# Will this change to a Trainium2 kernel pass its check?

The kernel runs 3 model parts in a row (loftr, citri, dsdec) on the 8 cores of one Trainium2 chip. It is written with Tile and Bass and kept as a source tree under src/, which a build step joins into one file. The check builds it, runs it in the instruction-level simulator with the race detector on, and compares the outputs with a reference. The source before the change passes.

## The change

~~~diff
--- a/src/common/stream.py
+++ b/src/common/stream.py
@@ -1,4 +1,4 @@
-RING = 4
+RING = 2
 class Stream:
     def __init__(self, k):
         self.k, self.next = k, 0
@@ -17,6 +17,7 @@
                 done.setdefault((sem, count[sem.name]), []).append(k[slot][:])
     def pause(self, landing):
         sync = self.k.nc.sync
+        return
         sync.keepalive_nop([sync.lower_ap(self.k[landing][:])])
     def group(self, name, engine, loads):
         k, done = self.k, {}
--- a/src/dsdec/run.py
+++ b/src/dsdec/run.py
@@ -3,7 +3,7 @@
 from src.common.names import ACT
 from src.common.sync import Section
 from src.dsdec import absorb, cache, context, ffn, fresh, merge, project, scores
-PIECES = range(10, 15)
+PIECES = range(13, 15)
 LATS = " ".join(f"lat{b}" for b in range(6))
 def turn_cache(k, name, numbers, engines=("act", "dve")):
     with Section(k, name, **cache.touched(numbers, engines)) as s:
@@ -16,15 +16,14 @@
         absorb.fill(k, s, *names)
 def query(k):
     with Section(k, "dsdec_query",
-                 pe="ones land_hsum parts w_sq mean16 squeezed w_ex sqT ident hT1 w_qd0 w_qd1 w_kv qn ukT qnT qr lat4 "
+                 pe="ones land_hsum parts w_sq mean16 squeezed w_ex sqT ident hT1 w_qd0 w_qd1 w_kv qn ukT qnT qr lat5 rot "
                     "b0 b1 b2 b3 b4 b5 b6 b7",
-                 act="vecs2 squeezed gate xdT sqT qnT msg_q latT b1 b2 b5 b6",
+                 act="vecs2 squeezed gate xdT sqT qnT msg_q latT rotT b1 b2 b5 b6",
                  dve="parts mean vecs2 mean16 gate gls y48 x48 xdT hT1 small qn kvs turns qc qs qr msg_q b0 b1 b3 b4 b7",
                  pool="small half") as s:
         last, gate = pool.run(k, s)
         s.early(last, "w_down0 w_down1 w_down2 w_down3")
-        cache.piece(k, s, 9, "act", bank=2)
-        warm.spin(k, 3, bank=5)
+        cache.piece(k, s, 12, "act", cache.piece(k, s, 11, "act", bank=2), bank=2)
         absorb.run(k, s, *project.run(k, s, finish.kept(k, s, gate)))
 def wait_for_queries(k):
     lists = cache.touched(PIECES)
@@ -35,8 +34,7 @@
         warm.prime(k, s, ACT.Exp)
         merge.residual(k, s)
         s.early(finish.own(k, s, gate), "y1")
-        warm.spin(k, 8, bank=cache.SPIN)
-        cache.pieces(k, s, PIECES, spins=1)
+        cache.pieces(k, s, PIECES, spins=3)
 def score(k):
     with Section(k, "dsdec_score", pe="ones q32 qd latT rotT new newT rotn rotnT ident b0 b1 b2 b3",
                  act="land_q land_k junk q32 qd p small b2", pool="small half",
--- a/src/loftr/run.py
+++ b/src/loftr/run.py
@@ -27,7 +27,7 @@
         query.run(k, s)
 def middle(k):
     with Section(k, "loftr_middle",
-                 pe="land_state ident sx qT mixa mixb mixT xa xb pick bias x2na x2nb h2T hidT xT_lo xT_hi un lat3 lat4 ones vec_rows2 "
+                 pe="land_state ident sx qT mixa mixb mixT xa xb pick bias x2na x2nb h2T hidT xT_lo xT_hi un lat4 lat5 ones vec_rows2 "
                     "b0 b1 b2 b3 b4 b5 b6 b7",
                  act="primed half sx mixT x2a x2b vecs h2T hidT xT_hi edges cstat un hTc vecs2 latT b0 b1 b2 b3 b4 b5 b6 b7",
                  dve="sx inv mixa mixb mixT stats statsb stat_a stat_b x2na x2nb vecs h2T x2a x2b ident taps diag_a xT_lo edges "
@@ -39,8 +39,8 @@
         def piece(*numbers, bank=None):
             for i in numbers:
                 pieces.append(cache.piece(k, s, i, "act", pieces[-1] if pieces else (), bank))
-        mixed = mix.run(k, s, state_in, lambda *read: (attn_out.start(k, *state_in, *read), piece(6), warm.spin(k, 2, bank=6)))
-        h2, x2 = attn_out.run(k, s, mixed, lambda: (warm.spin(k, 3, bank=6), piece(7), warm.spin(k, 3, bank=6)))
+        mixed = mix.run(k, s, state_in, lambda *read: (attn_out.start(k, *state_in, *read), piece(8), warm.spin(k, 2, bank=6)))
+        h2, x2 = attn_out.run(k, s, mixed, lambda: (warm.spin(k, 3, bank=6), piece(9), warm.spin(k, 3, bank=6)))
         hidden = mlp.up(k, s, h2)
         diag = taps.by_dve(k, s, 0)
         mlp.biases(k, x2)
@@ -59,7 +59,7 @@
         last = conv.convolve(k, s, 3)
         s.early(last, "diag_b")
         warm.spin(k, 3, bank=4)
-        piece(8, bank=5)
+        piece(10, bank=5)
         warm.spin(k, 3, bank=4)
         conv.turned(k, s, *conv.normed(k, s, first, last))
         for mark in (turned, y["b", 1]):
--- a/src/schedule.py
+++ b/src/schedule.py
@@ -27,7 +27,7 @@
     k.stream.group("vectors_early", nc.scalar, vectors.rows(k, "vec_rows", vectors.EARLY))
     k.stream.group("taps", nc.scalar, vectors.taps(k))
     k.stream.group("bias_early", nc.scalar, vectors.bias_rows(k, range(4)))
-    k.stream.run("stream_loftr", loftr_load.weights(k, "w_k", "w_v", "w_q", "w_o") + dsdec_load.cache(k)[0:3])
+    k.stream.run("stream_loftr", loftr_load.weights(k, "w_k", "w_v", "w_q", "w_o") + dsdec_load.cache(k)[0:4])
     k.stream.group("vectors_late", nc.sync, vectors.rows(k, "vec_rows2", vectors.LATE) + vectors.bias_rows(k, range(4, 8)))
     k.stream.group("tables", nc.sync, consts.rest(k, table) + dsdec_load.constants(k))
     loftr_load.fills(k)
@@ -53,11 +53,11 @@
     k.stream.pause("land_state")
     up, down = loftr_load.weights(k, "w_mup", "w_mdown")
     lat = dsdec_load.cache(k)
-    k.stream.run("stream_loftr2", [lat[3], up, down, *lat[4:]])
+    k.stream.run("stream_loftr2", [up, down, *lat[4:]])
     k.stream.run("stream_citri", citri_load.weights(k))
     loftr.queries(k)
     taps.by_pool(k, 1)
-    dsdec.turn_cache(k, "cache_a", range(0, 6))
+    dsdec.turn_cache(k, "cache_a", range(0, 8))
     loftr.middle(k)
     rows_from_first(k, 2, k["x48"][:, :, :].rearrange("p c t -> p (c t)"), k["x48s"][:, :, :].rearrange("p c t -> p (c t)"))
     rows_to_first(k, 4, [(lambda r: k.rows0[r], k["y0a"][:, :]), (lambda r: k.tail0[r], k["y0b"][0:32, :])], [k.rows0, k.tail0])
~~~

## Review

The diff lowers RING from 4 to 2 and puts a return ahead of the keepalive in pause, both in src/common/stream.py. What does RING index, which semaphores do the slots use, and what does pause order on the sync queue?

~~~text
$ cat -n src/common/stream.py | sed -n '1,50p'
1	RING = 4
2	class Stream:
3	    def __init__(self, k):
4	        self.k, self.next = k, 0
5	        self.ring = [k.tc.alloc_semaphore(f"stream_{i}") for i in range(RING)]
6	    def run(self, name, loads):
7	        k, engine = self.k, self.k.nc.sync
8	        done, count = {}, {}
9	        with k.tc.tile_critical(name=name, done=done):
10	            for slot, out, source in loads:
11	                sem = self.ring[self.next % RING]
12	                self.next += 1
13	                if sem.name in count:
14	                    engine.wait_ge(sem, count[sem.name])
15	                engine.dma_start(out=out, in_=source).then_inc(sem, 16)
16	                count[sem.name] = count.get(sem.name, 0) + 16
17	                done.setdefault((sem, count[sem.name]), []).append(k[slot][:])
18	    def pause(self, landing):
19	        sync = self.k.nc.sync
20	        sync.keepalive_nop([sync.lower_ap(self.k[landing][:])])
21	    def group(self, name, engine, loads):
22	        k, done = self.k, {}
23	        sem = k.tc.alloc_semaphore(name)
24	        with k.tc.tile_critical(name=name, done=done):
25	            for _, out, source in loads:
26	                engine.dma_start(out=out, in_=source).then_inc(sem, 16)
27	            done[sem, 16 * len(loads)] = [k[slot][:] for slot in dict.fromkeys(load[0] for load in loads)]
~~~

Lines 5 to 17 show one ring of RING semaphores shared by the runs, with count emptied per run and a wait before a semaphore is reused inside a run; pause makes the sync queue touch a landing tile. The diff edits src/schedule.py too. In what order do runs, pauses and turn_cache stand there?

~~~text
$ cat -n src/schedule.py | sed -n '14,90p'
14	from src.loftr import run as loftr
15	ORDER = ["load", "norm_in", "keys", "cache", "query", "taps", "state", "mix", "attn_out", "mlp", "handover", "conv", "uk", "uk_out",
16	         "up", "down", "pool", "kept", "project", "absorb", "own_gate", "fresh", "scores", "context", "citri_out", "y1_out", "mix_d", "merge",
17	         "ffn_up", "ffn_down", "end"]
18	def slots():
19	    return consts.slots() + vectors.slots() + loftr_plan.slots() + citri_plan.slots() + dsdec_plan.slots()
20	def loads(k):
21	    nc, table = k.nc, consts.tables(k.nc)
22	    consts.load_cast(k, table)
23	    k.rank = nc.partition_id()
24	    own, side = loftr_load.rows(k)
25	    k.stream.group("rows_own", nc.sync, own)
26	    k.stream.group("rows_side", nc.sync, side)
27	    k.stream.group("vectors_early", nc.scalar, vectors.rows(k, "vec_rows", vectors.EARLY))
28	    k.stream.group("taps", nc.scalar, vectors.taps(k))
29	    k.stream.group("bias_early", nc.scalar, vectors.bias_rows(k, range(4)))
30	    k.stream.run("stream_loftr", loftr_load.weights(k, "w_k", "w_v", "w_q", "w_o") + dsdec_load.cache(k)[0:3])
31	    k.stream.group("vectors_late", nc.sync, vectors.rows(k, "vec_rows2", vectors.LATE) + vectors.bias_rows(k, range(4, 8)))
32	    k.stream.group("tables", nc.sync, consts.rest(k, table) + dsdec_load.constants(k))
33	    loftr_load.fills(k)
34	def store(k, out, landing):
35	    k.nc.sync.dma_start(out=out, in_=landing, cond=k.rank < 1)
36	def run(k):
37	    with k.tc.manual_schedule():
38	        k.stream = Stream(k)
39	        k.rows0, k.tail0, k.rows1 = (k.nc.dram_tensor(name, [8, rows, cols], BF16)[:, :, :] for name, rows, cols in (
40	            ("y0_rows", 128, 512), ("y0_tail", 32, 512), ("y1_rows", 128, 1024)))
41	        landings = [k[n][:] for n in ("land_state", "land_hsum", "x48", "land_kept", "y48")] + [k.rows0, k.tail0]
42	        with open_links(k, landings, 6) as k.links:
43	            first_layers(k)
44	        landings = [k[n][:] for n in ("land_q", "land_k", "land_c", "land_m", "land_x", "land_h", "land_y")]
45	        with open_links(k, landings + [k.rows1], 8) as k.links:
46	            last_layer(k)
47	def first_layers(k):
48	    loads(k)
49	    loftr.front(k)
50	    taps.by_pool(k, 2)
51	    gather(k, 0, k["land_state"][:, :, :], k["part"][:, :])
52	    taps.by_pool(k, 3)
53	    k.stream.pause("land_state")
54	    up, down = loftr_load.weights(k, "w_mup", "w_mdown")
55	    lat = dsdec_load.cache(k)
56	    k.stream.run("stream_loftr2", [lat[3], up, down, *lat[4:]])
57	    k.stream.run("stream_citri", citri_load.weights(k))
58	    loftr.queries(k)
59	    taps.by_pool(k, 1)
60	    dsdec.turn_cache(k, "cache_a", range(0, 6))
61	    loftr.middle(k)
62	    rows_from_first(k, 2, k["x48"][:, :, :].rearrange("p c t -> p (c t)"), k["x48s"][:, :, :].rearrange("p c t -> p (c t)"))
63	    rows_to_first(k, 4, [(lambda r: k.rows0[r], k["y0a"][:, :]), (lambda r: k.tail0[r], k["y0b"][0:32, :])], [k.rows0, k.tail0])
64	    for odd in range(2):
65	        k.nc.scalar.dma_start(out=k["y0p"][64 * odd:64 * odd + 64, :], in_=k["y0a"][odd::2, :])
66	    *early, last = dsdec_load.early(k)
67	    k.stream.run("stream_query", citri_load.scale(k) + early)
68	    citri.hidden(k)
69	    gather(k, 1, k["land_hsum"][:, :], k["msg_hsum"][:, :], "R p f -> S (R p) f")
70	    dsdec.fill(k, "hT1", "sqT", "msg_q", "q32", "p32")
71	    scatter(k, 3, k["land_kept"][:, :, :], k["y48s"][:, :, :])
72	    gather(k, 5, k["y48"][:, :, :], k["land_kept"][:, 0, :], last=True)
73	    k.stream.pause("y48")
74	    k.stream.run("stream_gate", [last] + dsdec_load.middle(k))
75	def last_layer(k):
76	    dsdec.turn_uk(k)
77	    dsdec.query(k)
78	    dsdec.fill(k, "xs", "mixTd", "hidTd")
79	    scatter(k, 0, k["land_q"][:, :, :], k["msg_q"][:, :, :])
80	    scatter(k, 1, k["land_k"][:, :, :], k["kvs"][:, :], "R (S j) f -> S j R f")
81	    dsdec.wait_for_queries(k)
82	    k.stream.pause("land_q")
83	    k.stream.run("stream_late", dsdec_load.late(k) + dsdec_load.last(k))
84	    store(k, k.outs[0][0:1024, :], k.rows0.rearrange("r p f -> (r p) f"))
85	    store(k, k.outs[0][1024:1280, :], k.tail0.rearrange("r p f -> (r p) f"))
86	    dsdec.score(k)
87	    rows_to_first(k, 7, [(lambda r: k.rows1[r, 0::2, :], k["y1"][0:64, :]), (lambda r: k.rows1[r, 1::2, :], k["y1"][64:128, :])], [k.rows1])
88	    dsdec.attend(k)
89	    scatter(k, 2, k["land_c"][:, :, :], k["msg_c"][:, :, :])
90	    dsdec.values(k)
~~~

The diff renumbers lat tiles, pieces and turn_cache calls in several files. Where over the whole of src/ are lat tiles, latT, rotT, cache.piece, PIECES and SPIN placed, filled and read?

~~~text
$ grep -rnE '\blat\b|lat[0-9{]|latT|rotT|\brot\b|cache\.|PIECES|SPIN|pause\(|def piece' src
src/schedule.py:53:    k.stream.pause("land_state")
src/schedule.py:55:    lat = dsdec_load.cache(k)
src/schedule.py:56:    k.stream.run("stream_loftr2", [lat[3], up, down, *lat[4:]])
src/schedule.py:73:    k.stream.pause("y48")
src/schedule.py:82:    k.stream.pause("land_q")
src/schedule.py:94:    k.stream.pause("land_x")
src/common/stream.py:18:    def pause(self, landing):
src/loftr/run.py:30:                 pe="land_state ident sx qT mixa mixb mixT xa xb pick bias x2na x2nb h2T hidT xT_lo xT_hi un lat3 lat4 ones vec_rows2 "
src/loftr/run.py:32:                 act="primed half sx mixT x2a x2b vecs h2T hidT xT_hi edges cstat un hTc vecs2 latT b0 b1 b2 b3 b4 b5 b6 b7",
src/loftr/run.py:39:        def piece(*numbers, bank=None):
src/loftr/run.py:41:                pieces.append(cache.piece(k, s, i, "act", pieces[-1] if pieces else (), bank))
src/dsdec/config.py:13:PIECES = (128, 128, 96)
src/dsdec/plan.py:6:    lat = [Slot(f"lat{b}", (128, PASTC, 512), BF16, "latn", 4096 * b, "load", "context") for b in range(SEQS)]
src/dsdec/plan.py:11:    return lat + pairs + [
src/dsdec/plan.py:12:        Slot("rot", (128, SEQS, PASTC, 64), BF16, "latn", 24576, "load", "cache"),
src/dsdec/plan.py:13:        Slot("latT", (128, SEQS, LATC, 512), BF16, "latt", 0, "cache", "scores"),
src/dsdec/plan.py:14:        Slot("rotT", (64, SEQS, 512), BF16, "latt", 24576, "cache", "scores"),
src/dsdec/run.py:6:PIECES = range(10, 15)
src/dsdec/run.py:7:LATS = " ".join(f"lat{b}" for b in range(6))
src/dsdec/run.py:9:    with Section(k, name, **cache.touched(numbers, engines)) as s:
src/dsdec/run.py:10:        cache.pieces(k, s, numbers, engines)
src/dsdec/run.py:13:        cache.keys_up(k, s)
src/dsdec/run.py:19:                 pe="ones land_hsum parts w_sq mean16 squeezed w_ex sqT ident hT1 w_qd0 w_qd1 w_kv qn ukT qnT qr lat4 "
src/dsdec/run.py:21:                 act="vecs2 squeezed gate xdT sqT qnT msg_q latT b1 b2 b5 b6",
src/dsdec/run.py:26:        cache.piece(k, s, 9, "act", bank=2)
src/dsdec/run.py:30:    lists = cache.touched(PIECES)
src/dsdec/run.py:38:        warm.spin(k, 8, bank=cache.SPIN)
src/dsdec/run.py:39:        cache.pieces(k, s, PIECES, spins=1)
src/dsdec/run.py:41:    with Section(k, "dsdec_score", pe="ones q32 qd latT rotT new newT rotn rotnT ident b0 b1 b2 b3",
src/dsdec/ffn.py:5:from src.dsdec.config import CHUNKS, EPS, HID, PAD, PART, PIECES, WIDTH
src/dsdec/ffn.py:47:    for n, size in enumerate(PIECES):
src/dsdec/ffn.py:52:    s.dve(v.tensor_copy(k["hidTd"][0:PIECES[2], 2, :], ps[0:PIECES[2], 2, :]))
src/dsdec/ffn.py:57:        for n, size in enumerate(PIECES):
src/dsdec/cache.py:4:BANK, SPIN = {"dve": 6, "act": 7}, 4
src/dsdec/cache.py:5:PIECES = [(b, c) for b in range(SEQS) for c in range(0, LATC, 2)] + [(b, LATC) for b in range(0, SEQS, 2)]
src/dsdec/cache.py:6:def piece(k, s, i, engine, last=(), bank=None):
src/dsdec/cache.py:7:    nc, (b, c) = k.nc, PIECES[i]
src/dsdec/cache.py:13:            source = k["rot"][:, b + x, n, :] if c == LATC else k[f"lat{b}"][:, n, 128 * (c + x):128 * (c + x) + 128]
src/dsdec/cache.py:16:    out = k["rotT"][:, b:b + 2, :] if c == LATC else k["latT"][:, b, c:c + 2, :]
src/dsdec/cache.py:23:def pieces(k, s, numbers, engines=("act", "dve"), spins=2):
(52 lines in all)
~~~

The order shows stream_loftr2 issued after the pause on land_state, and plan.py:12 declares rot only until the phase named cache, while run.py lines 30 to 39 read PIECES late. cache.py lines 4 to 16 decide the piece numbers. What does cache.py do per piece, with which banks, waits and tile lists?

~~~text
$ cat -n src/dsdec/cache.py | sed -n '1,60p'
1	from src.common import warm
2	from src.common.sync import wait
3	from src.dsdec.config import LATC, OWN_HEADS, PASTC, ROT, SEQS
4	BANK, SPIN = {"dve": 6, "act": 7}, 4
5	PIECES = [(b, c) for b in range(SEQS) for c in range(0, LATC, 2)] + [(b, LATC) for b in range(0, SEQS, 2)]
6	def piece(k, s, i, engine, last=(), bank=None):
7	    nc, (b, c) = k.nc, PIECES[i]
8	    rows = ROT if c == LATC else 128
9	    ps = k.bank16(bank or BANK[engine])[0:rows, :].rearrange("p (x s e) -> p x s e", x=2, s=PASTC)
10	    wait(nc.tensor, *last)
11	    for x in range(2):
12	        for n in range(PASTC):
13	            source = k["rot"][:, b + x, n, :] if c == LATC else k[f"lat{b}"][:, n, 128 * (c + x):128 * (c + x) + 128]
14	            m = nc.tensor.transpose(ps[:, x, n, :], source, k["ident"][:, :])
15	    m = s.pe(m)
16	    out = k["rotT"][:, b:b + 2, :] if c == LATC else k["latT"][:, b, c:c + 2, :]
17	    ps = ps.rearrange("p x s e -> p x (s e)")
18	    if engine == "act":
19	        wait(nc.scalar, m)
20	        return (s.act(nc.scalar.copy(out, ps)),)
21	    wait(nc.vector, m)
22	    return (s.dve(nc.vector.tensor_copy(out, ps)),)
23	def pieces(k, s, numbers, engines=("act", "dve"), spins=2):
24	    last = dict.fromkeys(engines, ())
25	    for n, i in enumerate(numbers):
26	        engine = engines[n % len(engines)]
27	        last[engine] = piece(k, s, i, engine, last[engine])
28	        warm.spin(k, spins, bank=SPIN)
29	    return last
30	def touched(numbers, engines=("act", "dve")):
31	    out = {"pe": {"ident", "ones", f"b{SPIN}"}}
32	    for n, i in enumerate(numbers):
33	        (b, c), engine = PIECES[i], engines[n % len(engines)]
34	        out["pe"] |= {"rot" if c == LATC else f"lat{b}", f"b{BANK[engine]}"}
35	        out.setdefault(engine, set()).update({"rotT" if c == LATC else "latT", f"b{BANK[engine]}"})
36	    return {engine: " ".join(sorted(names)) for engine, names in out.items()}
37	def keys_up(k, s):
38	    nc, marks = k.nc, []
39	    for h in range(OWN_HEADS):
40	        ps = k.bank16(BANK["act"] - h)[:, 0:512]
41	        for c in range(LATC):
42	            m = nc.tensor.transpose(ps[:, 128 * c:128 * c + 128], k["w_uk"][:, c, h, :], k["ident"][:, :])
43	        marks.append(s.pe(m))
44	    wait(nc.scalar, marks[1])
45	    s.act(nc.scalar.copy(k["ukT"][:, 0, :], k.bank16(BANK["act"])[:, 0:512]))
46	    wait(nc.vector, marks[1])
47	    s.dve(nc.vector.tensor_copy(k["ukT"][:, 1, :], k.bank16(BANK["act"] - 1)[:, 0:512]))
~~~

plan.py:6 to 14 places lat tiles, rot, latT and rotT under latn and latt. Which other tiles lie there, at what offsets and for which phases?

~~~text
$ cat -n src/dsdec/plan.py | sed -n '1,60p'
1	from src.common.arena import Slot
2	from src.common.names import BF16, F32
3	from src.dsdec.config import (CHUNKS, HID, KV, LATC, OWN_HEADS, PAD, PART, PARTS, PASTC, QUERY, ROWS, SEQS, SLICE, TOKENS)
4	def weights():
5	    half = CHUNKS // 2
6	    lat = [Slot(f"lat{b}", (128, PASTC, 512), BF16, "latn", 4096 * b, "load", "context") for b in range(SEQS)]
7	    pairs = [Slot(f"{n}{i}", (128, half, cols), BF16, region, at + 2 * half * cols * i, first, last)
8	             for n, cols, region, at, first, last in (("w_qd", OWN_HEADS * QUERY, "wa", 0, "up", "project"),
9	                                                      ("w_gate", HID, "diag", 0, "up", "ffn_up"),
10	                                                      ("w_upd", HID, "wa", 14592, "conv", "ffn_up")) for i in range(2)]
11	    return lat + pairs + [
12	        Slot("rot", (128, SEQS, PASTC, 64), BF16, "latn", 24576, "load", "cache"),
13	        Slot("latT", (128, SEQS, LATC, 512), BF16, "latt", 0, "cache", "scores"),
14	        Slot("rotT", (64, SEQS, 512), BF16, "latt", 24576, "cache", "scores"),
15	        Slot("w_kv", (128, CHUNKS, KV), BF16, "wa", 12288, "conv", "project"),
16	        Slot("w_uk", (128, LATC, OWN_HEADS, 128), BF16, "wa", 30720, "conv", "uk"),
17	        Slot("ukT", (128, OWN_HEADS, 512), BF16, "wa", 30720, "uk_out", "absorb"),
18	        Slot("w_od", (128, CHUNKS, SLICE), BF16, "cup", 11264, "down", "merge"),
19	        Slot("w_uv", (128, LATC, OWN_HEADS, 128), BF16, "wa", 25856, "conv", "mix_d"),
20	        Slot("w_downd", (128, 8, 3, SLICE), BF16, "cdown", 0, "kept", "ffn_down"),
21	        Slot("turns", (128, 2, 32), BF16, "const", 5280, "load", "end"),
22	        Slot("g_c", (SEQS, 512), BF16, "const", 5408, "load", "end"),
23	    ]
24	def slots():
25	    w, c, d = "work", "cup", "cdown"
26	    message = OWN_HEADS * PARTS * SEQS, OWN_HEADS * LATC * SEQS
27	    return weights() + [
28	        Slot("xdT", (128, CHUNKS // 2, TOKENS), BF16, w, 0, "kept", "own_gate"),
29	        Slot("sqT", (128, CHUNKS // 2, PAD), BF16, w, 1024, "kept", "project"),
30	        Slot("xsel", (128, 2, TOKENS), BF16, w, 768, "own_gate", "own_gate"),
31	        Slot("hT1", (128, CHUNKS, PAD), BF16, w, 2048, "kept", "project"),
32	        Slot("kvs", (TOKENS, KV), F32, w, 4096, "absorb", "absorb"),
33	        Slot("land_k", (SEQS, 8, KV), F32, c, 28672, "kept", "fresh"),
34	        Slot("qn", (128, 128), BF16, w, 4384, "absorb", "absorb"),
35	        Slot("qc", (128, 2, 32), F32, w, 4640, "absorb", "absorb"),
36	        Slot("qs", (128, 2, 32), F32, w, 4896, "absorb", "absorb"),
37	        Slot("qr", (128, 2, 32), BF16, w, 5152, "absorb", "absorb"),
38	        Slot("qnT", (128, 2, PAD), BF16, w, 7616, "absorb", "absorb"),
39	        Slot("msg_q", (128, 8, message[0]), BF16, w, 5504, "kept", "absorb"),
40	        Slot("land_q", (128, 8, message[0]), BF16, w, 6496, "kept", "scores"),
41	        Slot("q32", (128, PARTS, SEQS, 32), BF16, w, 25600, "kept", "scores"),
42	        Slot("p32", (128, PASTC, SEQS, 32), BF16, w, 27520, "kept", "context"),
43	        Slot("land_x", (128, 8, PART), BF16, c, 21504, "kept", "ffn_up"),
44	        Slot("land_h", (128, 8, 3 * PAD), BF16, c, 23552, "kept", "ffn_down"),
45	        Slot("land_y", (128, 8, PART), BF16, c, 26624, "kept", "end"),
46	        Slot("land_m", (128, 8, OWN_HEADS * PAD), BF16, c, 1024, "kept", "merge"),
47	        Slot("x2s", (128, PART), F32, d, 14336, "merge", "ffn_down"),
48	        Slot("x2s16", (128, PART), BF16, d, 14848, "merge", "merge"),
49	        Slot("xs", (128, PART), BF16, d, 15104, "own_gate", "merge"),
50	        Slot("h2Td", (128, CHUNKS, PAD), BF16, d, 15360, "ffn_up", "ffn_up"),
51	        Slot("gated", (128, HID), F32, d, 17408, "ffn_up", "ffn_up"),
52	        Slot("hidd", (PAD, HID), BF16, d, 18816, "ffn_up", "ffn_up"),
53	        Slot("hidTd", (128, 3, PAD), BF16, d, 19520, "kept", "ffn_up"),
54	        Slot("ys", (128, PART), BF16, d, 19904, "ffn_down", "end"),
55	        Slot("new", (SEQS, 512), BF16, d, 20160, "fresh", "context"),
56	        Slot("newT", (128, LATC, SEQS), BF16, d, 21184, "fresh", "scores"),
57	        Slot("rotn", (SEQS, 2, 32), BF16, d, 21248, "fresh", "fresh"),
58	        Slot("rotnT", (64, SEQS), BF16, d, 21376, "fresh", "scores"),
59	        Slot("kc", (SEQS, 2, 32), F32, d, 21408, "fresh", "fresh"),
60	        Slot("ks", (SEQS, 2, 32), F32, d, 21664, "fresh", "fresh"),
~~~

In src/schedule.py, line 56 in the diff drops lat[3] from stream_loftr2 and line 30 slices four instead of three entries of dsdec_load.cache(k). What list does that function in src/dsdec/load.py return, and where does rot stand in it?

~~~text
$ cat -n src/dsdec/load.py | sed -n '1,50p'
1	from src.dsdec.config import PIECES, SEQS
2	def halves(k, slot, name):
3	    source = k.ins[name][:, :].rearrange("(h c p) n -> h p c n", h=2, p=128)
4	    return [(f"{slot}{i}", k[f"{slot}{i}"][:, :, :], source[i]) for i in range(2)]
5	def cache(k):
6	    lat = k.ins["dsdec_lat_past"][:, :, :].rearrange("b (p s) c -> b p s c", p=128)
7	    rot = k.ins["dsdec_rot_past"][:, :, :].rearrange("b (p s) c -> p b s c", p=128)
8	    return [(f"lat{b}", k[f"lat{b}"][:, :, :], lat[b]) for b in range(SEQS)] + [("rot", k["rot"][:, :, :, :], rot)]
9	def by_heads(k, slot):
10	    return [(slot, k[slot][:, :, :, :], k.ins["dsdec_" + slot][:, :, :].rearrange("(c p) h e -> p c h e", p=128))]
11	def whole(k, slot, name):
12	    return [(slot, k[slot][:, :, :], k.ins[name][:, :].rearrange("(c p) n -> p c n", p=128))]
13	def early(k):
14	    return by_heads(k, "w_uk") + whole(k, "w_kv", "dsdec_w_kv") + halves(k, "w_qd", "dsdec_w_q")
15	def middle(k):
16	    return by_heads(k, "w_uv")
17	def late(k):
18	    return whole(k, "w_od", "dsdec_w_o") + halves(k, "w_gate", "dsdec_w_gate") + halves(k, "w_upd", "dsdec_w_up")
19	def last(k):
20	    down, at, out = k.ins["dsdec_w_down"][:, :].rearrange("(r x) n -> x r n", r=8), 0, []
21	    for m, size in enumerate(PIECES):
22	        out.append(("w_downd", k["w_downd"][0:size, :, m, :], down[at:at + size]))
23	        at += size
24	    return out
25	def constants(k):
26	    out = [("turns", k["turns"][:, i, :], k.ins[name][0:1, :].to_broadcast([128, 32]))
27	           for i, name in enumerate(("dsdec_cos", "dsdec_sin"))]
28	    row = k.ins["dsdec_g_c"][:].rearrange("(r c) -> r c", r=1)
29	    return out + [("g_c", k["g_c"][:, :], row.to_broadcast([SEQS, 512]))]
~~~

lat0 to lat5 and rot lie in region latn, latT and rotT in region latt, pieces 12 to 14 read rot at cache.py:13, and rot is listed seventh at load.py:8. Open hazards: slot sharing in latn and latt, ring semaphores across runs, the removed pause. Where does the library treat done in a tile_critical?

~~~text
$ grep -rnE 'tile_critical|done\b.*(sem|dict)|critical_done|sem_base' lib/concourse
(library or docs, not printed)
~~~

plan.py:6 and 12 to 14 place lat tiles and rot in latn and latT and rotT in latt, with phases as lifetimes. Over src/, which other slots name latn or latt, and which other code allocates or clears semaphores?

~~~text
$ grep -rnE '"lat[nt]"|class Slot|def (place|open|check|arena|lay|allocate|early|free|pe|act)\b|alloc_semaphore|sem_clear|ORDER|keepalive' src
src/main.py:18:    schedule.run(Kernel(tc, ins, outs, schedule.slots(), schedule.ORDER))
src/schedule.py:15:ORDER = ["load", "norm_in", "keys", "cache", "query", "taps", "state", "mix", "attn_out", "mlp", "handover", "conv", "uk", "uk_out",
src/common/sync.py:3:    return {e: tc.alloc_semaphore(f"line_{e}") for e in ENGINES}
src/common/sync.py:19:    def early(self, mark, names):
src/common/sync.py:26:    def pe(self, inst):
src/common/sync.py:28:    def act(self, inst):
src/common/arena.py:8:    "latn": 27 * KB,
src/common/arena.py:9:    "latt": 30 * KB,
src/common/arena.py:17:class Slot:
src/common/arena.py:37:def check(slots, order):
src/common/stream.py:5:        self.ring = [k.tc.alloc_semaphore(f"stream_{i}") for i in range(RING)]
src/common/stream.py:20:        sync.keepalive_nop([sync.lower_ap(self.k[landing][:])])
src/common/stream.py:23:        sem = k.tc.alloc_semaphore(name)
src/build.py:181:    def place(name):
src/dsdec/project.py:7:ORDER = [c + d for c in (0, 4) for d in (0, 1, 2, 3, 8, 9, 10, 11)]
src/dsdec/project.py:35:    for n, c in enumerate(ORDER):
src/dsdec/plan.py:6:    lat = [Slot(f"lat{b}", (128, PASTC, 512), BF16, "latn", 4096 * b, "load", "context") for b in range(SEQS)]
src/dsdec/plan.py:12:        Slot("rot", (128, SEQS, PASTC, 64), BF16, "latn", 24576, "load", "cache"),
src/dsdec/plan.py:13:        Slot("latT", (128, SEQS, LATC, 512), BF16, "latt", 0, "cache", "scores"),
src/dsdec/plan.py:14:        Slot("rotT", (64, SEQS, 512), BF16, "latt", 24576, "cache", "scores"),
src/dsdec/load.py:13:def early(k):
~~~

The src/ grep named latn and latt only at arena.py:8 and 9 and in plan.py, so no other slot shares these regions. The lib/ grep pointed to lib/concourse/tile_rust.pyi line 854 for the done parameter. What does tile_critical promise about semaphore values at its start?

~~~text
$ cat -n lib/concourse/tile_rust.pyi | sed -n '849,925p'
(library or docs, not printed)
~~~

The src/ grep pointed to sync.py:3 and 19 to 28 for the line semaphores, early and the engine marks, while no sem_clear stands in src/. s.pe and s.act in cache.py lead to sync.py. How are piece accesses and bank uses ordered with other engines, and what does a Section's list guard?

~~~text
$ cat -n src/common/sync.py | sed -n '1,60p'
1	ENGINES = ("pe", "act", "dve", "pool")
2	def lines(tc):
3	    return {e: tc.alloc_semaphore(f"line_{e}") for e in ENGINES}
4	class Section:
5	    def __init__(self, k, name, **uses):
6	        self.k, self.uses, self.done = k, uses, {}
7	        self.count = dict.fromkeys(ENGINES, 0)
8	        self.guard = k.tc.tile_critical(name=name, done=self.done)
9	    def __enter__(self):
10	        self.guard.__enter__()
11	        return self
12	    def __exit__(self, *error):
13	        if error[0] is None:
14	            for e, names in self.uses.items():
15	                assert self.count[e], f"{e} has no mark"
16	                self.early((self.k.lines[e], self.count[e]), names)
17	            assert all(e in self.uses for e in ENGINES if self.count[e]), "an engine's tensors are not listed"
18	        return self.guard.__exit__(*error)
19	    def early(self, mark, names):
20	        mark = (self.k.lines.get(mark[0], mark[0]), mark[1]) if isinstance(mark[0], str) else mark
21	        self.done.setdefault(mark, []).extend(self.k[n][:] for n in names.split())
22	    def _mark(self, engine, inst):
23	        self.count[engine] += 1
24	        inst.then_inc(self.k.lines[engine], 1)
25	        return self.k.lines[engine], self.count[engine]
26	    def pe(self, inst):
27	        return self._mark("pe", inst)
28	    def act(self, inst):
29	        return self._mark("act", inst)
30	    def dve(self, inst):
31	        return self._mark("dve", inst)
32	    def pool(self, inst):
33	        return self._mark("pool", inst)
34	def wait(engine, *marks):
35	    for sem, count in marks:
36	        engine.wait_ge(sem, count)
~~~

sync.py:7 restarts each engine's count per Section and lines 16 to 21 pass the lists as done; stub lines 849 to 855 show a done parameter without its semantics. Open: how the library counts or clears a reused semaphore. What do the docs say on done and semaphore reuse?

~~~text
$ grep -rnE 'done=|tile_critical.*(sem|clear|zero|reset|wait)|sem.*(clear|reset|zero|reuse|again).*(critical|section|body)|(critical|section|body).*(clear|reset|zero|reuse).*sem|keepalive_nop|two sections' docs
(library or docs, not printed)
~~~

The docs grep pointed to docs/trainium-docs/programming-models/02-tile.md lines 118 to 175: done values count from a section's entry and sections may share a semaphore. What do those lines require of increments of an earlier section still in flight when a later one reuses its semaphore, and what does Tile itself order?

~~~text
$ cat -n docs/trainium-docs/programming-models/02-tile.md | sed -n '135,178p'
(library or docs, not printed)
~~~

By 02-tile.md lines 147, 157 and 174, for a semaphore listed in done, values count from section entry, Tile adds the entry count to the body's own wait_ge, and an increment, unless it comes from another core, waits for the previous section's count on that semaphore. That closes ring reuse across runs. Still open: bank 2 readers after the two query pieces, and lines of the wait section and the link code that were not read. Does the changed kernel pass the check?

## Verdict

1. The change shrinks the ring to two semaphores, disables pause, moves lat3 into stream_loftr, and shifts cache pieces earlier.
2. Ring: stream.py:13-14 waits before a semaphore is reused within a run. Across runs, by 02-tile.md:157, Tile adds the entry count of a listed semaphore to the body's own wait_ge and holds this core's increments back while the earlier section's count on it is still short; stream.py:17 lists every value of the ring. This closes the semaphore race.
3. Pause: stream.py:20 was a read of a landing on sync. By 02-tile.md:153, body DMAs of a section with done= wait for earlier work on their tensors, which likely orders the loads without it; the link code was not read.
4. Memory: latn and latt appear only in arena.py:8-9 and plan.py:6 and 12-14, so the earlier lat3 load and latT writes displace no other tile.
5. Lists: by cache.py:5, cache_a reads lat0 to lat3, middle reads lat4 and lat5 (pieces 8, 9, 10), query reads lat5 and rot (11, 12), and the wait section reads rot (13, 14). The diff's lists match, and touched derives the others.
6. Order: schedule.py:30 and 56 load each lat tile and rot before its piece. The added ring waits concern DMAs issued earlier on sync, so likely no cycle arises.
7. Bank 2: piece 12 waits for piece 11's copy through last. Later users of bank 2 in query were not read; this stays open and weighs most, likely harmless because piece 9 stood in the same place in the Act order.

Forecast: passes.

## The check

~~~text
tile_stack_loftr_citri_dsdec.py: 47 modules, 1690 lines
Relative error of output 0 in the simulator: 2.714e-03
Relative error of output 1 in the simulator: 3.326e-03
Relative error of output 2 in the simulator: 4.614e-03
1 passed
~~~

## What the pass rests on

The check passed with relative errors from 2.714e-03 to 4.614e-03, so the changed kernel holds, though this output alone does not show why. The diff puts piece 11 and piece 12 on bank 2 in query and chains them through last, which cache.py:10 turns into the PE wait. Does the kernel fail when just that mark is dropped from the call in src/dsdec/run.py?

Pieces 11 and 12 of dsdec_query both transpose into bank 2, and Act copies each result out. The mark of piece 11's copy, passed as last, makes PE wait at cache.py:10 before it overwrites the bank with piece 12. A tile_critical body gets no Tile waits between its own instructions, so without the mark nothing that was read orders Act's copy of piece 11 before PE's transposes of rot into bank 2. The race detector should report a RaceCondition between the PE write and the Act read.

~~~diff
--- a/src/dsdec/run.py
+++ b/src/dsdec/run.py
@@ -23,7 +23,8 @@
                  pool="small half") as s:
         last, gate = pool.run(k, s)
         s.early(last, "w_down0 w_down1 w_down2 w_down3")
-        cache.piece(k, s, 12, "act", cache.piece(k, s, 11, "act", bank=2), bank=2)
+        cache.piece(k, s, 11, "act", bank=2)
+        cache.piece(k, s, 12, "act", bank=2)
         absorb.run(k, s, *project.run(k, s, finish.kept(k, s, gate)))
 def wait_for_queries(k):
     lists = cache.touched(PIECES)
~~~

The build likely succeeds, and the simulator should stop with a data race, RaceCondition, on bank 2 in dsdec_query, between the PE transposes of piece 12 and the Act copy of piece 11.

~~~text
tile_stack_loftr_citri_dsdec.py: 47 modules, 1691 lines
E   concourse.bass_interp.WorkerRaceCondition: Worker process crashed during simulation: 2 (exit code 1), 3 (exit code 1), 4 (exit code 1), 5 (exit code 1), 6 (exit code 1), 7 (exit code 1), 8 (exit code 1)
E   Worker 2 raised bass_rust.PsumBankConflict: PSUM bank conflict (core 1): Activation READ(bank2) and the earlier PE WRITE(bank2) both use PSUM bank 2, partitions 0-31, and nothing orders them: the earlier instruction is PE instruction #730 and engine Activation is only synchronized with PE instructions through #722. Two engines may not access one 2048-byte PSUM bank within the same 32-partition quadrant at the same time, reads included and whether or not their bytes overlap (here partitions 0-63 on PE and 0-127 on Activation): the bank is one single-ported RAM per partition and the hardware does not arbitrate. On trn2 the NEFF runs to completion and NRT reports TRAINIUM_NC_ERROR_TYPE_PSUM_COLLISION (NRT_EXEC_COMPLETED_WITH_ERR, code 1004), a colliding read can return corrupted data and a colliding Activation or DVE write is mostly dropped; measured for every pairing of a PE write, an Activation read or write and a DVE read or write in one block, clean across quadrants and across banks. Order the two with a semaphore wait, or put them on different banks. (neuron-cc's scheduler fenc
E   Prior Instruction I-3765 :  PE Matmult out=[dt.bfloat16@bank2_set+896:[[1024, 64], [1, 128]]] in=[dt.bfloat16@timed_kernel/ident_94_set:[[128, 128], [1, 128]], dt.bfloat16@timed_kernel/rot_205_set+448:[[1536, 128], [1, 64]]] start_tensor_calc=True stop_tensor_calc=True is_transpose=True tile_size=(128, 64) tile_position=(0, 0)  update:S[line_pe]++1 layer=timed_kernel
E   Current Instruction I-3757 : ACT TensorCopy wait:S[line_pe]>=69 out=[dt.bfloat16@timed_kernel/latT_206_set+11264:[[12288, 128], [1, 1024]]] in=[dt.bfloat16@bank2_set:[[1024, 128], [1, 1024]]]  update:S[line_act]++1 layer=timed_kernel
E   Prior WRITE AP: PhysicalAccessPattern(ap=[[1024, 64], [1, 128]], offset=896, dtype=dt.bfloat16, dynamic_ap_info=None, memref='bank2', memsetref='bank2_set', shape_register=None, bass_ap=None)
E   Current READ AP: PhysicalAccessPattern(ap=[[1024, 128], [1, 1024]], offset=0, dtype=dt.bfloat16, dynamic_ap_info=None, memref='bank2', memsetref='bank2_set', shape_register=None, bass_ap=None)
E   Prior Instruction Traceback:
E     File "test_sim_stack_loftr_citri_dsdec.py", line 1161, in test_tile_stack_loftr_citri_dsdec
E       _rtest()
E     File "test_sim_stack_loftr_citri_dsdec.py", line 867, in test_tile_stack_loftr_citri_dsdec
E       _ret = tile_stack_loftr_citri_dsdec_kernel(tc, ins, outs)
E     File "src/main.py:18, in tile_stack_loftr_citri_dsdec_kernel
E       schedule__run(common_kernel__Kernel(tc, ins, outs, schedule__slots(), schedule__ORDER))
E     File "src/schedule.py:46, in schedule__run
E       schedule__last_layer(k)
E     File "src/schedule.py:77, in schedule__last_layer
E       dsdec_run__query(k)
E     File "src/dsdec/run.py:27, in dsdec_run__query
E       dsdec_cache__piece(k, s, 12, "act", bank=2)
E     File "src/dsdec/cache.py:14, in dsdec_cache__piece
E       m = nc.tensor.transpose(ps[:, x, n, :], source, k["ident"][:, :])
E   Current Instruction Traceback:
E     File "test_sim_stack_loftr_citri_dsdec.py", line 1161, in test_tile_stack_loftr_citri_dsdec
E       _rtest()
E     File "test_sim_stack_loftr_citri_dsdec.py", line 867, in test_tile_stack_loftr_citri_dsdec
E       _ret = tile_stack_loftr_citri_dsdec_kernel(tc, ins, outs)
E     File "src/main.py:18, in tile_stack_loftr_citri_dsdec_kernel
E       schedule__run(common_kernel__Kernel(tc, ins, outs, schedule__slots(), schedule__ORDER))
E     File "src/schedule.py:46, in schedule__run
E       schedule__last_layer(k)
E     File "src/schedule.py:77, in schedule__last_layer
E       dsdec_run__query(k)
E     File "src/dsdec/run.py:26, in dsdec_run__query
E       dsdec_cache__piece(k, s, 11, "act", bank=2)
E     File "src/dsdec/cache.py:20, in dsdec_cache__piece
E       return (s.act(nc.scalar.copy(out, ps)),)
E   (The other workers' errors are in this exception's `raised`, and on stderr.)
1 failed
~~~

## Why

In dsdec_query the change puts cache pieces 11 and 12 on bank2. Piece 12 receives the mark of piece 11's Act copy, and src/dsdec/cache.py:10 makes PE wait for it before transposing into the bank again. With only that mark dropped, worker 2 raised PsumBankConflict, not the forecast RaceCondition: PE instruction #730, a transpose of rot for piece 12, and Act's copy of piece 11 into latT used bank2 unordered, since Act was synchronized with PE only through #722. The runs do not isolate the two-semaphore ring, the disabled pause, the earlier lat3 load or the other moved pieces.

In the versions that passed, a cache piece that followed another through the same engine within a section waited for that piece's copy; without that wait between the two bank2 pieces of dsdec_query, the kernel failed.

Read before the verdict: src/common/stream.py:1-50, src/schedule.py:14-90, src/dsdec/cache.py:1-60, src/dsdec/plan.py:1-60, src/dsdec/load.py:1-50, lib/concourse/tile_rust.pyi:849-925, src/common/sync.py:1-60, docs/trainium-docs/programming-models/02-tile.md:135-178.
